# Will this change to a Trainium2 kernel pass its check?

The kernel runs 3 model parts in a row (vitl, musicgen, llama1b) on the 8 cores of one Trainium2 chip. It is written with Tile and Bass and kept as a source tree under src/, which a build step joins into one file. The check builds it, runs it in the instruction-level simulator with the race detector on, and compares the outputs with a reference. The source before the change passes.

## The change

~~~diff
--- a/src/llama1b/config.py
+++ b/src/llama1b/config.py
@@ -4,6 +4,7 @@
 MINE = 24
 SENDERS = 4
 PAIRS = 4
-PIECES = 2
+HT = 8
+CHUNKS = 4
 OUT = 256
 
--- a/src/llama1b/down.py
+++ b/src/llama1b/down.py
@@ -1,26 +1,54 @@
 from src.common import exchange, rank0
-from src.common.dims import P
+from src.common.dims import HALF, P
 from src.common.order import whole
-from src.llama1b.config import L, OUT, PIECES, ROWS, SENDERS
-def run(k):
-    nc, w, (sliced, mm, out) = k.nc, k.stream.w[L + "w_down"], k.s_heads[:3]
-    ps = k.banks.f(6)[:ROWS, :OUT]
-    done = {(sliced, 1): whole(k.rawAll), (mm, 1): whole(*k.hidAll, *w.pieces, k.ident, k.raw), (out, 1): whole(k.lown, k.banks.t[6])}
+from src.llama1b.config import CHUNKS, HT, L, OUT, ROWS
+def shares(k):
+    nc, w, (mm, even, odd) = k.nc, k.stream.w[L + "w_down"], k.s_heads[:3]
+    bank = lambda n: k.banks.f(n)[:ROWS, :]
+    hid = lambda m: k.hid[m // 2][:, m % 2 * ROWS : (m % 2 + 1) * ROWS]
+    done = {(mm, CHUNKS): whole(*k.hid, *w.pieces, k.selected, k.hi)}
+    for n in range(CHUNKS):
+        done[(even if n % 2 == 0 else odd, n // 2 + 1)] = whole(k.lpart[n], k.banks.t[n])
+    def products(n, first, last):
+        for m in range(first, last):
+            one = nc.tensor.matmul(bank(n), hid(m), w.at(m)[:, HALF * n : HALF * (n + 1)], start=False, stop=m == HT - 1)
+        if last == HT:
+            one.then_inc(mm, 1)
     with k.tc.tile_critical(name="llama_down", done=done):
-        nc.gpsimd.tensor_copy(k.raw[:].rearrange("p b (r t) -> p b r t", r=SENDERS), k.rawAll[:, :SENDERS, :].rearrange("p r (b t) -> p b r t", b=2)).then_inc(sliced, 1)
-        nc.tensor.wait_ge(sliced, 1)
-        for b in range(2):
-            nc.tensor.matmul(ps[:, b * P : (b + 1) * P], k.raw[:, b, :], k.ident[:], start=b == 0, stop=False, skip_group_check=True)
-        for g in range(PIECES):
+        for n in range(CHUNKS):
+            nc.tensor.matmul(bank(n), k.selected[:, n % 2, :ROWS], k.hi[:], start=True, stop=False)
+        for n in range(2):
+            products(n, 0, HT - 2)
+        for n in range(CHUNKS):
+            products(n, HT - 2 if n < 2 else 0, HT)
+            out, src = k.lpart[n][:], bank(n).rearrange("p (s f) -> p s f", s=8)
+            if n % 2:
+                nc.scalar.wait_ge(mm, n + 1)
+                nc.scalar.copy(out, src).then_inc(odd, 1)
+            else:
+                nc.vector.wait_ge(mm, n + 1)
+                nc.vector.tensor_copy(out, src).then_inc(even, 1)
+def opened(k):
+    return exchange.opened(k, [t[:] for t in k.lparts])
+def send(k, cc):
+    for n in range(CHUNKS):
+        exchange.scatter(cc, n, k.lparts[n][:], k.lpart[n][:])
+def total(k):
+    nc, (mm, out) = k.nc, k.s_mlp[:2]
+    width = OUT // CHUNKS
+    ps = k.banks.f(4)[:ROWS, :OUT]
+    done = {(mm, 1): whole(*k.lparts, k.ident), (out, 1): whole(k.lown, k.banks.t[4])}
+    with k.tc.tile_critical(name="llama_total", done=done):
+        for n in range(CHUNKS):
             for r in range(8):
-                for i in range(4):
-                    last = (g, r, i) == (PIECES - 1, 7, 3)
-                    one = nc.tensor.matmul(ps, k.hidAll[g][:, r, i * ROWS : (i + 1) * ROWS], w.at(8 * r + 4 * g + i), start=False, stop=last, skip_group_check=True)
+                one = nc.tensor.matmul(ps[:, width * n : width * (n + 1)], k.ident[:ROWS, :ROWS], k.lparts[n][:, r, :], start=r == 0, stop=r == 7)
         one.then_inc(mm, 1)
         nc.vector.wait_ge(mm, 1)
         nc.vector.tensor_copy(k.lown[:], ps).then_inc(out, 1)
 def store(k):
     with exchange.opened(k, [k.lall[:]]) as cc:
         rank0.send(k, cc, [[k.lall[:, r, :]] for r in range(8)], [k.lown[:]])
-    k.nc.sync.dma_start(out=k.outs[2].rearrange("p (r f) -> p r f", r=8), in_=k.lall[:])
+    out = k.outs[2].rearrange("p (n r f) -> p n r f", n=CHUNKS, r=8)
+    for n in range(CHUNKS):
+        k.nc.sync.dma_start(out=out[:, n], in_=k.lall[:, :, OUT // CHUNKS * n : OUT // CHUNKS * (n + 1)])
 
--- a/src/llama1b/gate_up.py
+++ b/src/llama1b/gate_up.py
@@ -1,14 +1,14 @@
-from src.common import exchange, warm
+from src.common import warm
 from src.common.dims import ACT, ALU, KT, P
 from src.common.order import whole
-from src.llama1b.config import L, PAIRS, PIECES, ROWS, SENDERS
+from src.llama1b.config import L, PAIRS, ROWS, SENDERS
 def run(k):
     nc, w, (mm, silu, hid) = k.nc, k.stream.w, k.s_attend[:3]
     weights = w[L + "w_gate"], w[L + "w_up"]
     tokens = lambda kt: k.uAll[:, :SENDERS, kt, :]
     used = [p for x in weights for p in x.pieces[: KT // x.step]]
     pair = lambda g: k.banks.f(4 + g % 2)[:, : 4 * ROWS].rearrange("p (i t) -> p i t", i=4)
-    done = {(mm, PAIRS): whole(k.uAll, *used) + warm.spun(k), (silu, PAIRS): []} | {(hid, 2 * g + 2): whole(k.hid[g]) for g in range(PIECES)}
+    done = {(mm, PAIRS): whole(k.uAll, *used) + warm.spun(k), (silu, PAIRS): []} | {(hid, g + 1): whole(k.hid[g]) for g in range(PAIRS)}
     done[(hid, PAIRS)] += whole(*k.silu, *k.banks.t[4:6])
     with k.tc.tile_critical(name="llama_gate_up", done=done):
         warm.spin(k, 12)
@@ -27,10 +27,5 @@
                 nc.scalar.wait_ge(hid, g - 1)
             nc.scalar.activation(k.silu[g % 2][:], pair(g)[:, 0:2, :], ACT.Silu).then_inc(silu, 1)
             nc.vector.wait_ge(silu, g + 1)
-            nc.vector.tensor_tensor(k.hid[g // 2][:].rearrange("p (i t) -> p i t", i=4)[:, g % 2 * 2 : g % 2 * 2 + 2, :], pair(g)[:, 2:4, :], k.silu[g % 2][:], ALU.mult).then_inc(hid, 1)
-def opened(k):
-    return exchange.opened(k, [t[:] for t in k.hidAll])
-def send(k, cc):
-    for g in range(PIECES):
-        exchange.gather(cc, g, k.hidAll[g][:], k.hid[g][:])
+            nc.vector.tensor_tensor(k.hid[g][:].rearrange("p (i t) -> p i t", i=2), pair(g)[:, 2:4, :], k.silu[g % 2][:], ALU.mult).then_inc(hid, 1)
 
--- a/src/llama1b/plan.py
+++ b/src/llama1b/plan.py
@@ -1,16 +1,15 @@
 from src.common.dims import F32, KT, P
-from src.llama1b.config import MINE, OUT, PIECES, ROWS
+from src.llama1b.config import CHUNKS, MINE, OUT, PAIRS, ROWS
 def place(k):
     ar = k.arena
     k.uOwn = ar.place("uOwn", [P, KT, MINE])
-    k.rawOwn = ar.place("rawOwn", [P, 8, 2 * MINE])
     at = ar.mid
     k.uAll = ar.place("uAll", [P, 8, KT, MINE], offset=at)
-    k.rawAll = ar.place("rawAll", [P, 8, 2 * MINE], offset=at + 3072)
-    k.raw = ar.place("raw", [P, 2, ROWS], offset=at + 3840)
-    k.silu = [ar.place(f"silu{i}", [P, 2, ROWS], F32, offset=at + 4224 + 768 * i) for i in range(2)]
-    k.hid = [ar.place(f"hid{g}", [P, 4 * ROWS], offset=at + 5760 + 768 * g) for g in range(PIECES)]
-    k.hidAll = [ar.place(f"hidAll{g}", [P, 8, 4 * ROWS], offset=ar.big + 6144 * g) for g in range(PIECES)]
+    k.silu = [ar.place(f"silu{i}", [P, 2, ROWS], F32, offset=at + 3072 + 768 * i) for i in range(2)]
+    k.hid = [ar.place(f"hid{g}", [P, 2 * ROWS], offset=at + 4608 + 384 * g) for g in range(PAIRS)]
+    at, width = ar.big, OUT // CHUNKS
+    k.lpart = [ar.place(f"lpart{n}", [ROWS, 8, width], offset=at + 1024 * n) for n in range(CHUNKS)]
+    k.lparts = [ar.place(f"lparts{n}", [ROWS, 8, width], offset=at + 4096 + 1024 * n) for n in range(CHUNKS)]
     k.lown = ar.place("lown", [ROWS, OUT], offset=ar.wide)
     k.lall = ar.place("lall", [ROWS, 8, OUT])
 
--- /dev/null
+++ b/src/llama1b/residual.py
@@ -0,0 +1,19 @@
+from concourse import bass
+from src.common.dims import ALU, P
+from src.common.order import whole
+from src.llama1b.config import MINE
+def place(k):
+    k.selected = k.arena.place("selected", [P, 2, 8 * MINE])
+    k.odd_rows = k.arena.place("odd_rows", [P, 2, MINE], offset=k.arena.mid)
+def build(k, pid):
+    pool, made = k.nc.gpsimd, k.s_rows
+    with k.tc.tile_critical(name="llama_residual", done={(made, 4): whole(k.odd_rows), (made, 6): whole(k.selected)}):
+        pool.memset(k.odd_rows[:], 0.0).then_inc(made, 1)
+        pool.memset(k.selected[:], 0.0).then_inc(made, 1)
+        for c in range(2):
+            pool.wait_ge(made, c + 2)
+            pool.affine_select(k.odd_rows[:, c, :], k.odd_rows[:, c, :], pattern=[[-2, MINE]], channel_multiplier=1, base=-64 * c - 1, compare_op=ALU.not_equal, fill=1.0).then_inc(made, 1)
+        pool.wait_ge(made, 4)
+        for c in range(2):
+            pool.tensor_copy(k.selected[:, c, bass.ds(pid * MINE, MINE)], k.odd_rows[:, c, :]).then_inc(made, 1)
+
--- a/src/llama1b/rows.py
+++ b/src/llama1b/rows.py
@@ -1,14 +1,13 @@
 from src.common import exchange, fold, rownorm, warm
 from src.common.dims import ACT, ALU, HALF, KT, OWN, P, PAD
 from src.common.order import whole
-from src.llama1b.config import MINE
 def run(k):
     nc, v, ready, hi, y = k.nc, k.nc.vector, k.s_fold, k.s_pair[0], k.banks.f(rownorm.Y)
-    st, root, scaled, turn, out, raw = k.s_norm
+    st, root, scaled, turn, out, _ = k.s_norm
     column = lambda i, n=1: k.stats[:, i : i + n]
     done = {(ready, 1): whole(*k.parts, k.lo), (hi, 1): whole(k.hi), (st, 6): whole(k.st6, k.swap), (root, 2): whole(k.eps_rms)}
-    done |= {(scaled, 1): whole(k.stats, k.root, k.banks.t[rownorm.Y]), (turn, 2): whole(k.hn) + warm.spun(k)}
-    done |= {(out, 2): whole(k.uOwn, k.banks.t[2]), (raw, 4): whole(k.rawOwn, k.banks.t[3])}
+    done |= {(scaled, 1): whole(k.stats, k.root, k.banks.t[rownorm.Y]), (turn, 1): whole(k.hn) + warm.spun(k)}
+    done |= {(out, 2): whole(k.uOwn, k.banks.t[2])}
     with k.tc.tile_critical(name="llama_rows", done=done):
         nc.scalar.preload_act_table_set(rownorm.TABLE)
         fold.rows(k, [k.hi, k.lo], None, ready, 10)
@@ -33,24 +32,16 @@
         v.wait_ge(hi, 1)
         v.wait_ge(root, 2)
         v.tensor_scalar(k.hn[:], y, k.root[:], None, ALU.mult).then_inc(scaled, 1)
-        turned = [k.banks.h(2 + i)[:, :HALF].rearrange("p (j r) -> p j r", j=4) for i in range(2)]
-        for i, (rows, sem) in enumerate(((k.hn, scaled), (k.hi, hi))):
-            nc.tensor.wait_ge(sem, 1)
-            for j in range(4):
-                one = nc.tensor.transpose(turned[i][:, j, :], rows[:, j * P : (j + 1) * P], k.ident[:])
-            one.then_inc(turn, 1)
-        odd = lambda i, c: turned[i][:, :, PAD * c + 1 : PAD * c + OWN : 2]
+        turned = k.banks.h(2)[:, :HALF].rearrange("p (j r) -> p j r", j=4)
+        nc.tensor.wait_ge(scaled, 1)
+        for j in range(4):
+            one = nc.tensor.transpose(turned[:, j, :], k.hn[:, j * P : (j + 1) * P], k.ident[:])
+        one.then_inc(turn, 1)
         v.wait_ge(turn, 1)
         for c in range(2):
-            v.tensor_copy(k.uOwn[:, 4 * c : 4 * c + 4, :], odd(0, c)).then_inc(out, 1)
-        v.wait_ge(turn, 2)
-        for c in range(2):
-            for twice in range(2):
-                at = 4 * twice + 2 * c
-                v.tensor_copy(k.rawOwn[:, at : at + 2, :].rearrange("p s (b t) -> p (s b) t", b=2), odd(1, c)).then_inc(raw, 1)
+            v.tensor_copy(k.uOwn[:, 4 * c : 4 * c + 4, :], turned[:, :, PAD * c + 1 : PAD * c + OWN : 2]).then_inc(out, 1)
 def opened(k):
-    return exchange.opened(k, [exchange.flat(k.uAll), k.rawAll[:]])
+    return exchange.opened(k, [exchange.flat(k.uAll)])
 def send(k, cc):
     exchange.gather(cc, 0, exchange.flat(k.uAll), exchange.flat(k.uOwn))
-    exchange.scatter(cc, 1, k.rawAll[:], k.rawOwn[:])
 
--- a/src/main.py
+++ b/src/main.py
@@ -5,9 +5,9 @@
 def input_shard_spec():
     spec = {}
     for name in ("vitl_w_q", "vitl_w_k", "vitl_w_v", "vitl_w_up", "musicgen_w_q", "musicgen_w_k", "musicgen_w_v", "musicgen_w_ck", "musicgen_w_cv",
-                 "musicgen_w_up", "llama1b_w_gate", "llama1b_w_up", "llama1b_w_down"):
+                 "musicgen_w_up", "llama1b_w_gate", "llama1b_w_up"):
         spec[name] = COLS
-    for name in ("vitl_w_down", "musicgen_w_down"):
+    for name in ("vitl_w_down", "musicgen_w_down", "llama1b_w_down"):
         spec[name] = ROWS
     for name in ("vitl_b_q", "vitl_b_k", "vitl_b_v", "vitl_b_up"):
         spec[name] = (EVERYONE,)
--- a/src/schedule.py
+++ b/src/schedule.py
@@ -1,7 +1,7 @@
 from src import weights
 from src.common import affine, consts, heads, mlp, outproj, rownorm, rows_out, selfattn, vectors
 from src.common.stream import Stream
-from src.llama1b import combine, down, gate_up
+from src.llama1b import combine, down, gate_up, residual
 from src.llama1b import plan as llama_plan
 from src.llama1b import rows as llama_rows
 from src.musicgen import blocks as musicgen
@@ -23,6 +23,7 @@
     finish.place(k)
     musicgen_plan.place(k)
     llama_plan.place(k)
+    residual.place(k)
     rows_out.place(k)
     k.stream = Stream(k)
     k.go, k.s_pool = k.sems("stream", "go pool")
@@ -41,7 +42,7 @@
     consts.build(k)
     load(weights.START[:1])
     vectors.load(k, vectors.REST, k.nc.sync, k.s_kept)
-    inputs.rows(k)
+    residual.build(k, inputs.rows(k))
     load(weights.START[1:])
     load(weights.VITL_OUT, (k.go, 2))
     load(weights.VITL_FEED_FORWARD, (k.go, 3))
@@ -82,12 +83,13 @@
         llama_rows.run(k)
         llama_rows.send(k, cc)
     rows_out.keep(k)
-    with gate_up.opened(k) as cc:
-        gate_up.run(k)
-        gate_up.send(k, cc)
     rows_out.send(k, 1)
     rows_out.store(k, 0)
     rows_out.store(k, 1)
-    down.run(k)
+    with down.opened(k) as cc:
+        gate_up.run(k)
+        down.shares(k)
+        down.send(k, cc)
+    down.total(k)
     down.store(k)
 
--- a/src/vitl/inputs.py
+++ b/src/vitl/inputs.py
@@ -23,4 +23,5 @@
         sync.dma_start(out=k.mem[:], in_=k.ins["musicgen_mem"][:, :]).then_inc(mem, 16)
         for i, name in enumerate(("b_o", "b_down")):
             sync.dma_start(out=k.bias_rows[32 * i : 32 * i + 1, :], in_=k.ins[L + name].rearrange("(a f) -> a f", a=1)).then_inc(mem, 16)
+    return pid
 
~~~

## Review

The diff adds residual.build with a semaphore k.s_rows, waits on counts 2, 3 and 4, and takes s_heads and s_mlp slices in down.py. Which lines of src/ define and use s_rows, s_heads, s_mlp, s_attend and s_norm, so that the counts in the new code can be compared with other increments?

~~~text
$ grep -rnE 's_rows|s_heads|s_mlp|s_attend|s_norm|inputs\.rows|llama1b_w_down|w_down' src
src/main.py:8:                 "musicgen_w_up", "llama1b_w_gate", "llama1b_w_up", "llama1b_w_down"):
src/main.py:10:    for name in ("vitl_w_down", "musicgen_w_down"):
src/vitl/norm_in.py:10:    nc, xs, (st, root, norm, turn) = k.nc, k.xs, k.s_mlp[:4]
src/vitl/norm_in.py:38:    nc, (even, odd) = k.nc, k.s_mlp[4:6]
src/vitl/inputs.py:13:    pool, sync, clear, came, mem = k.nc.gpsimd, k.nc.sync, k.s_pair[0], k.s_pool, k.s_rows
src/vitl/inputs.py:15:    done = {(clear, 2): whole(k.mixR), (came, 32): whole(k.own), (mem, 48): whole(k.bias_rows, k.mem)}
src/vitl/inputs.py:25:            sync.dma_start(out=k.bias_rows[32 * i : 32 * i + 1, :], in_=k.ins[L + name].rearrange("(a f) -> a f", a=1)).then_inc(mem, 16)
src/vitl/plan.py:8:    k.bias_rows = ar.place("bias_rows", [33, D])
src/vitl/finish.py:6:    done = {(k.s_fold, 1): whole(*k.parts, k.bias_rows, k.ones, k.lo)}
src/vitl/finish.py:10:        fold.rows(k, [k.hi, k.lo], k.bias_rows[32:33, :], k.s_fold, 6)
src/vitl/blocks.py:28:        outproj.run(k, L + "out", k.stream.w[L + "w_o"], mix_lhs(k), [k.mixR, k.own, k.bias_rows], [k.own], k.bias_rows[0:1, :], (5, 14), True, ACT.Sigmoid)
src/musicgen/cross.py:7:    nc, w, (clear, mm, out) = k.nc, k.stream.w[L + "w_cq"], k.s_mlp[:3]
src/musicgen/cross.py:25:    nc, (score, low, exp, total, norm, turn, even, odd, mixed, out) = k.nc, k.s_attend
src/musicgen/source.py:8:    turned, copied, mm, out = k.s_mlp[:4]
src/schedule.py:44:    inputs.rows(k)
src/common/selfattn.py:12:    k.s_attend = k.sems("attend", "score low exp total norm turn even odd mix out")
src/common/selfattn.py:15:    score, low, exp, total, norm, turn, even, odd, mixed, out = k.s_attend
src/common/mlp.py:14:    k.s_mlp = k.sems("mlp", "up sig hid down even odd clear")
src/common/mlp.py:20:    nc, banks, (up, sig, hid, down, even, odd, clear) = k.nc, k.banks, k.s_mlp
src/common/mlp.py:21:    w_up, w_down = k.stream.w[layer + "w_up"], k.stream.w[layer + "w_down"]
src/common/mlp.py:22:    done = {(up, HT): whole(*w_up.pieces, *reads) + warm.spun(k), (hid, HT): whole(*banks.t[0:4], k.hid_bias[0]), (down, KT): whole(*w_down.pieces, k.hidT), (clear, PIECES): whole(*k.parts)}
src/common/mlp.py:52:            mm = nc.tensor.matmul(high[n], w_down.at(m)[:, i * P : (i + 1) * P], k.hidT[:, m, :], start=m == 0, stop=m == HT - 1)
src/common/vectors.py:28:    nc, (halves, rows), cols, (turned, copied) = k.nc, k.vec_rows[i], k.cols[i], k.s_norm[:2]
src/common/outproj.py:5:    (k.s_rows,) = k.sems("outproj", "rows")
src/common/outproj.py:7:    nc, rows, y = k.nc, k.s_rows, k.banks.f(rownorm.Y)
src/common/heads.py:9:    k.s_heads = k.sems("heads", "mm q k v")
src/common/heads.py:11:    nc, w, (mm, q, kk, v) = k.nc, k.stream.w, k.s_heads
src/common/rownorm.py:13:    k.s_norm = k.sems("norm", "st root left turn out raw")
src/common/rownorm.py:28:    nc, v, y, (st, root, left, turn, out, _) = k.nc, k.nc.vector, k.banks.f(Y), k.s_norm
src/common/rownorm.py:61:    st, root, left, turn, out, _ = k.s_norm
src/common/rownorm.py:68:    nc.scalar.wait_ge(k.s_norm[2], 1)
src/weights.py:4:HEADS, OUT, FEED_FORWARD = (("w_q", 1), ("w_k", 1), ("w_v", 1)), ("w_o", 4), (("w_up", 2), ("w_down", 2))
src/weights.py:14:MUSICGEN_FEED_FORWARD = named(LLAMA, ("w_up", 8, 7, 8), ("w_down", 8, 0, 5))
src/weights.py:15:LLAMA_ROWS = named(LLAMA, ("w_down", 8, 5, 8))
src/llama1b/down.py:6:    nc, w, (sliced, mm, out) = k.nc, k.stream.w[L + "w_down"], k.s_heads[:3]
src/llama1b/rows.py:7:    st, root, scaled, turn, out, raw = k.s_norm
src/llama1b/combine.py:6:    nc, (scaled, added) = k.nc, k.s_heads[2:]
src/llama1b/gate_up.py:6:    nc, w, (mm, silu, hid) = k.nc, k.stream.w, k.s_attend[:3]
~~~

The grep answered: k.s_rows is created at outproj.py:5 and is also mem in vitl/inputs.py:13, with (mem, 48) at line 15, directly before residual.build uses it as made. In inputs.rows, who increments and who waits, is every wait for mem explicit or left to the critical's end, and on which engine does pid live?

~~~text
$ cat -n src/vitl/inputs.py | sed -n '1,30p'
1	from concourse import bass
2	from src.common import rownorm
3	from src.common.dims import HALF, OWN, P, PAD
4	from src.common.order import whole
5	from src.vitl.config import L
6	def positions(k):
7	    came = k.stream.sem[4:7]
8	    with k.tc.tile_critical(name="vitl_x", done={(s, 16): whole(k.xs[t]) for t, s in enumerate(came)}):
9	        for t in range(3):
10	            k.nc.sync.dma_start(out=k.xs[t][:], in_=k.ins[L + "x"][t * P : (t + 1) * P, :]).then_inc(came[t], 16)
11	        k.nc.scalar.preload_act_table_set(rownorm.TABLE)
12	def rows(k):
13	    pool, sync, clear, came, mem = k.nc.gpsimd, k.nc.sync, k.s_pair[0], k.s_pool, k.s_rows
14	    pid = pool.partition_id()
15	    done = {(clear, 2): whole(k.mixR), (came, 32): whole(k.own), (mem, 48): whole(k.bias_rows, k.mem)}
16	    with k.tc.tile_critical(name="vitl_inputs", done=done):
17	        pool.memset(k.own[:], 0.0).then_inc(clear, 1)
18	        pool.memset(k.mixR[:, 8 * OWN :], 0.0).then_inc(clear, 1)
19	        pool.wait_ge(clear, 2)
20	        for c in range(2):
21	            own = k.ins[L + "x"][bass.ds(pid * OWN, OWN), HALF * c : HALF * (c + 1)]
22	            pool.dma_start(out=k.own[PAD * c : PAD * c + OWN, :], in_=own).then_inc(came, 16)
23	        sync.dma_start(out=k.mem[:], in_=k.ins["musicgen_mem"][:, :]).then_inc(mem, 16)
24	        for i, name in enumerate(("b_o", "b_down")):
25	            sync.dma_start(out=k.bias_rows[32 * i : 32 * i + 1, :], in_=k.ins[L + name].rearrange("(a f) -> a f", a=1)).then_inc(mem, 16)
~~~

Lines 13-25 answered: sync raises mem by three DMAs of 16, no wait for mem stands in rows, and pid lives on gpsimd. The first hazard from this is that residual.build reuses the semaphore while those DMAs may be in flight. Where is tile_critical defined, and where are its done semaphores cleared or waited for between criticals?

~~~text
$ grep -rnE 'tile_critical|critical_done|done_sem|sem_clear|clear_sem|\bdone\b.*(sem|Sem)' lib/concourse
(library or docs, not printed)
~~~

The lib grep pointed to tile_rust.pyi lines 849-854 for the definition and the done argument, but did not show where the semaphores are cleared. What do lines 840-900 say about how the done semaphores are cleared before reuse and what orders two criticals on the same semaphore?

~~~text
$ cat -n lib/concourse/tile_rust.pyi | sed -n '845,905p'
(library or docs, not printed)
~~~

Lines 849-855 of tile_rust.pyi gave the signature with the optional done dictionary and did not show how its semaphores are cleared. Where do the docs describe the done entries of a critical, with their semaphores' reset, reuse and ordering?

~~~text
$ grep -rnE 'done=|tile_critical.*(semaphore|clear|zero)|semaphore.*(reuse|cleared|zeroed|reset)' docs
(library or docs, not printed)
~~~

The docs grep pointed to 02-tile.md lines 118-173: line 147 lets sections share a semaphore, since each listed value is counted from where its own section begins. What do lines 135-175 require for a section that shares a semaphore with an earlier section, as k.s_rows now is?

~~~text
$ cat -n docs/trainium-docs/programming-models/02-tile.md | sed -n '135,178p'
(library or docs, not printed)
~~~

Lines 147-168 answered: a listed value starts from its own section's beginning, and an increment made on this core holds until the count of the section before is full, so sharing k.s_rows with mem is allowed. But a listed value must be true, and (made, 4) lists odd_rows, which the diff's two copies still read at increments 5 and 6. Since down.py takes k.s_heads from heads.py:9, does heads.py place or write tiles over arena.mid, where odd_rows lies?

~~~text
$ cat -n src/common/heads.py | sed -n '1,50p'
1	from src.common.dims import ACT, ALU, KT, P, TOK
2	from src.common import warm
3	from src.common.order import whole
4	TILES = TOK // P
5	def place(k):
6	    ar, at = k.arena, k.arena.mid
7	    k.qT, k.kT = ar.place("qT", [P, TOK], offset=at), ar.place("kT", [P, TOK], offset=at + 768)
8	    k.v = ar.place("v", [P, TILES, P], offset=at + 1536)
9	    k.s_heads = k.sems("heads", "mm q k v")
10	def project(k, layer, rhs, lhs, reads, bias, spins=0, go=False):
11	    nc, w, (mm, q, kk, v) = k.nc, k.stream.w, k.s_heads
12	    banks = [k.banks.f(i)[:, :TOK] for i in range(3)]
13	    names = [layer + n for n in ("w_q", "w_k", "w_v")]
14	    done = {(mm, 3): whole(*reads, *(p for n in names for p in w[n].pieces)) + (warm.spun(k) if spins else [])}
15	    done |= {(s, 1): whole(t, k.banks.t[i]) for i, (s, t) in enumerate(((q, k.qT), (kk, k.kT), (v, k.v)))}
16	    with k.tc.tile_critical(name=layer + "qkv", done=done):
17	        warm.spin(k, spins)
18	        for kt in range(KT):
19	            for i in range(2):
20	                one = nc.tensor.matmul(banks[i], w[names[i]].at(kt), rhs(kt), start=kt == 0, stop=kt == KT - 1)
21	                if kt == KT - 1:
22	                    one.then_inc(mm, 1)
23	                elif go and kt == i == 0:
24	                    one.then_inc(k.go, 1)
25	        for t in range(TILES):
26	            for kt in range(KT):
27	                one = nc.tensor.matmul(banks[2][:, t * P : (t + 1) * P], lhs(kt, t), w[names[2]].at(kt), start=kt == 0, stop=kt == KT - 1)
28	        one.then_inc(mm, 1)
29	        nc.vector.wait_ge(mm, 1)
30	        nc.vector.tensor_scalar(k.qT[:], banks[0], bias[0], 0.125, ALU.add, ALU.mult).then_inc(q, 1)
31	        nc.scalar.wait_ge(mm, 2)
32	        nc.scalar.activation(k.kT[:], banks[1], ACT.Identity, bias=bias[1]).then_inc(kk, 1)
33	        nc.scalar.wait_ge(mm, 3)
34	        nc.scalar.copy(k.v[:].rearrange("p t c -> p (t c)"), banks[2]).then_inc(v, 1)
~~~

Heads.py answered: qT lies at arena.mid (line 7), 768 bytes for kT's offset, over odd_rows, and vector writes it at line 30, where the wait written in the body is for mm. For odd_rows Tile goes by the listed 4, and the copies count 5 and 6. Open hazards: that race; the lpart and bank reuse; the shared s_heads counts. In schedule.py, what stands between residual.build and the first qkv, and which engine loads weights.START[1:]?

~~~text
$ cat -n src/schedule.py | sed -n '12,91p'
12	from src.vitl import finish, inputs, norm_in
13	from src.vitl import plan as vitl_plan
14	def place(k):
15	    k.col, k.cols, k.vec_rows = {}, [], []
16	    vitl_plan.place(k)
17	    rownorm.place(k)
18	    heads.place(k)
19	    selfattn.place(k)
20	    outproj.place(k)
21	    affine.place(k)
22	    mlp.place(k)
23	    finish.place(k)
24	    musicgen_plan.place(k)
25	    llama_plan.place(k)
26	    rows_out.place(k)
27	    k.stream = Stream(k)
28	    k.go, k.s_pool = k.sems("stream", "go pool")
29	def run(k):
30	    place(k)
31	    with k.tc.manual_schedule():
32	        start(k)
33	        vitl_layer(k)
34	        musicgen_layer(k)
35	        llama_layer(k)
36	def start(k):
37	    load = k.stream.load
38	    inputs.positions(k)
39	    load(weights.FIRST)
40	    vectors.load(k, vectors.FIRST, k.nc.scalar, k.stream.sem[7])
41	    consts.build(k)
42	    load(weights.START[:1])
43	    vectors.load(k, vectors.REST, k.nc.sync, k.s_kept)
44	    inputs.rows(k)
45	    load(weights.START[1:])
46	    load(weights.VITL_OUT, (k.go, 2))
47	    load(weights.VITL_FEED_FORWARD, (k.go, 3))
48	    load(weights.VITL_FINISH, (k.go, 4))
49	    norm_in.run(k)
50	    vectors.turn(k, 0, (0, 1))
51	    norm_in.gains(k)
52	def vitl_layer(k):
53	    vitl.attention(k)
54	    vectors.turn(k, 1, (4, 5))
55	    source.run(k)
56	    vitl.feed_forward_gains(k)
57	    vitl.output(k)
58	    vitl.feed_forward(k)
59	    musicgen.head_gains(k)
60	    with vitl.opened_h(k) as cc:
61	        finish.run(k)
62	        vitl.gather_h(k, cc)
63	    rows_out.keep(k)
64	    k.stream.load(weights.MUSICGEN_HEADS, (k.go, 5))
65	def musicgen_layer(k):
66	    musicgen.attention(k)
67	    musicgen.query_gains(k)
68	    k.stream.load(weights.MUSICGEN_OUT, (k.go, 6))
69	    musicgen.output(k)
70	    cross.queries(k)
71	    k.stream.load(weights.MUSICGEN_FEED_FORWARD, (k.go, 7))
72	    cross.attend(k)
73	    musicgen.cross_output(k)
74	    musicgen.feed_forward_gains(k)
75	    tiles = [(name, kt) for name in ("w_gate", "w_up") for kt in range(8)]
76	    combine.run(k, tiles[:11])
77	    musicgen.feed_forward(k)
78	    combine.run(k, tiles[11:])
79	    k.stream.load(weights.LLAMA_ROWS, (k.go, 8))
80	def llama_layer(k):
81	    with llama_rows.opened(k) as cc:
82	        llama_rows.run(k)
83	        llama_rows.send(k, cc)
84	    rows_out.keep(k)
85	    with gate_up.opened(k) as cc:
86	        gate_up.run(k)
87	        gate_up.send(k, cc)
88	    rows_out.send(k, 1)
89	    rows_out.store(k, 0)
90	    rows_out.store(k, 1)
91	    down.run(k)
~~~

Schedule.py answered for the order: norm_in.run, vectors.turn and norm_in.gains stand between residual.build and vitl.attention under manual_schedule, and loads of START[1:] follow it; their engine was not shown. Which lines of src/ issue on gpsimd or use arena.mid, big or wide, so that any path ordering the odd_rows copies before qT can be found?

~~~text
$ grep -rnE 'gpsimd|s_pool|\.mid\b|\.big\b|\.wide\b|k\.go\b' src
src/vitl/norm_in.py:34:                        mm.then_inc(k.go, 1)
src/vitl/inputs.py:13:    pool, sync, clear, came, mem = k.nc.gpsimd, k.nc.sync, k.s_pair[0], k.s_pool, k.s_rows
src/vitl/plan.py:4:    k.xs = [ar.place(f"xs{t}", [P, D], offset=ar.big + 2 * D * t) for t in range(3)]
src/vitl/plan.py:5:    k.hT = [ar.place(f"hT{kt}", [P, TOK], offset=ar.big + 6144 + 768 * kt) for kt in range(KT)]
src/vitl/plan.py:7:    k.own = ar.place("own", [P, HALF], offset=ar.wide + 7168)
src/musicgen/cross.py:11:            nc.gpsimd.memset(k.cq[g][:], 0.0).then_inc(clear, 1)
src/musicgen/cross.py:12:        nc.gpsimd.memset(k.cmix[:], 0.0).then_inc(clear, 1)
src/musicgen/plan.py:5:    at = ar.wide
src/musicgen/plan.py:9:    at = ar.mid
src/musicgen/blocks.py:13:            k.nc.gpsimd.tensor_copy(out, k.hAll[:, :, kt, :]).then_inc(moved, 1)
src/schedule.py:28:    k.go, k.s_pool = k.sems("stream", "go pool")
src/schedule.py:46:    load(weights.VITL_OUT, (k.go, 2))
src/schedule.py:47:    load(weights.VITL_FEED_FORWARD, (k.go, 3))
src/schedule.py:48:    load(weights.VITL_FINISH, (k.go, 4))
src/schedule.py:64:    k.stream.load(weights.MUSICGEN_HEADS, (k.go, 5))
src/schedule.py:68:    k.stream.load(weights.MUSICGEN_OUT, (k.go, 6))
src/schedule.py:71:    k.stream.load(weights.MUSICGEN_FEED_FORWARD, (k.go, 7))
src/schedule.py:79:    k.stream.load(weights.LLAMA_ROWS, (k.go, 8))
src/common/selfattn.py:7:    ar, at = k.arena, k.arena.mid
src/common/arena.py:7:        self.big = base
src/common/arena.py:8:        self.mid = self.big + BIG
src/common/arena.py:9:        self.wide = self.mid + MID
src/common/arena.py:10:        self.ring = self.wide + WIDE
src/common/rows_out.py:6:    k.rows_sent = k.arena.place("rows_sent", [P, HALF], offset=k.arena.wide + 6144)
src/common/mlp.py:9:    k.sig = [ar.place(f"sig{i}", [P, TOK], F32, offset=ar.mid + 1536 * i) for i in range(2)]
src/common/mlp.py:10:    k.hidT = ar.place("hidT", [P, HT, TOK], offset=ar.mid + 3072)
src/common/mlp.py:11:    k.part = [ar.place(f"part{g}", [P, 8, 4 * OWN], offset=ar.big + 3072 * g) for g in range(PIECES)]
src/common/mlp.py:12:    k.parts = [ar.place(f"parts{g}", [P, 8 * 4 * OWN + PAD - OWN], offset=ar.big + 6144 + 3136 * g) for g in range(PIECES)]
src/common/mlp.py:35:                mm.then_inc(k.go, 1)
src/common/mlp.py:57:            nc.gpsimd.memset(k.parts[g][:, 8 * 4 * OWN :], 0.0).then_inc(clear, 1)
src/common/consts.py:8:    ar, pool = k.arena, k.nc.gpsimd
src/common/vectors.py:11:    at = k.arena.wide + 4096 + 1536 * i
src/common/fold.py:15:                        one.then_inc(k.go, 1)
src/common/outproj.py:17:                    one.then_inc(k.go, 1)
src/common/heads.py:6:    ar, at = k.arena, k.arena.mid
src/common/heads.py:24:                    one.then_inc(k.go, 1)
src/llama1b/down.py:10:        nc.gpsimd.tensor_copy(k.raw[:].rearrange("p b (r t) -> p b r t", r=SENDERS), k.rawAll[:, :SENDERS, :].rearrange("p r (b t) -> p b r t", b=2)).then_inc(sliced, 1)
src/llama1b/plan.py:7:    at = ar.mid
src/llama1b/plan.py:13:    k.hidAll = [ar.place(f"hidAll{g}", [P, 8, 4 * ROWS], offset=ar.big + 6144 * g) for g in range(PIECES)]
src/llama1b/plan.py:14:    k.lown = ar.place("lown", [ROWS, OUT], offset=ar.wide)
(41 lines in all)
~~~

Of 41 matching lines 40 were printed: none shows gpsimd in norm_in.py, vectors.py or heads.py, where a line after residual.build could let Pool signal vector before qT; one line is unseen. Stream.py shows no gpsimd line. Which engine do the loads use there, and does w.at for llama1b_w_down follow a ROWS shard of eight 2048-wide tiles?

~~~text
$ cat -n src/common/stream.py | sed -n '1,60p'
1	from src.common.arena import RING
2	from src.common.dims import P
3	from src.common.order import whole
4	SLOTS = 8
5	def k_rows(name, src):
6	    if name.endswith(("_w_ck", "_w_cv")):
7	        view = src.rearrange("(p a) n -> p a n", p=P)
8	        return lambda kt, n: view[:, kt : kt + n, :]
9	    if src.shape[0] == 1024 and name.endswith(("_w_q", "_w_k", "_w_v", "_w_cq", "_w_up")):
10	        view = src.rearrange("(c p j) n -> p c (j n)", c=2, j=4)
11	        cols = src.shape[1]
12	        return lambda kt, n: view if n == 8 else view[:, kt // 4, kt % 4 * cols : (kt % 4 + n) * cols]
13	    view = src.rearrange("(a p) n -> p a n", p=P)
14	    return lambda kt, n: view[:, kt : kt + n, :]
15	class Weight:
16	    def __init__(self, step, cols):
17	        self.step, self.cols, self.by_index = step, cols, {}
18	    @property
19	    def pieces(self):
20	        return [self.by_index[i] for i in sorted(self.by_index)]
21	    def piece(self, kt):
22	        return self.by_index[kt // self.step]
23	    def at(self, kt):
24	        return self.piece(kt)[:, kt % self.step, :]
25	class Stream:
26	    def __init__(self, k):
27	        self.k, self.at, self.n, self.w = k, 0, 0, {}
28	        self.sem = k.sems("stream", " ".join(f"s{i}" for i in range(SLOTS)))
29	    def load(self, plan, hold=None):
30	        nc, done, count = self.k.nc, {}, [0] * SLOTS
31	        with self.k.tc.tile_critical(name="stream", done=done):
32	            if hold is not None:
33	                nc.sync.wait_ge(*hold)
34	            for name, pieces, *some in plan:
35	                src = self.k.ins[name]
36	                kts, cols = src.shape[0] // P, src.shape[1]
37	                step = kts // pieces
38	                rows = k_rows(name, src)
39	                w = self.w.setdefault(name, Weight(step, cols))
40	                for i in range(*some or (0, pieces)):
41	                    size = step * cols * 2
42	                    if self.at + size > RING:
43	                        self.at = 0
44	                    t = self.k.arena.place(f"{name}_{i}", [P, step, cols], offset=self.k.arena.ring + self.at)
45	                    self.at += size
46	                    s = self.n % SLOTS
47	                    if count[s]:
48	                        nc.sync.wait_ge(self.sem[s], 16 * count[s])
49	                    source = rows(i * step, step)
50	                    out = t[:] if tuple(source.shape) == tuple(t.shape) else t[:].rearrange("p (c j) n -> p c (j n)", c=step // 4) if step == 8 else t[:].rearrange("p j n -> p (j n)")
51	                    nc.sync.dma_start(out=out, in_=source).then_inc(self.sem[s], 16)
52	                    count[s] += 1
53	                    done[(self.sem[s], 16 * count[s])] = whole(t)
54	                    self.n += 1
55	                    w.by_index[i] = t
~~~

Stream.py answered: line 51 issues the loads on sync, not on Pool, and lines 36-38 give eight pieces of 2048 columns for the ROWS shard. The odd_rows copies remain unordered with qT. Down.py now scatters four transfers, where gate_up.py gathered two: does exchange.py have a slot and semaphore for transfers 2 and 3?

~~~text
$ cat -n src/common/exchange.py | sed -n '1,50p'
1	from src.common.dims import CORES
2	GROUP = [list(range(CORES))]
3	def opened(k, outs, stream=None):
4	    return k.tc.collective(replica_groups=GROUP, shared_outs=outs, sems=len(outs), stream=stream)
5	def gather(cc, i, every, mine, pattern="R p f -> S p R f"):
6	    inc = cc.remote_dma_broadcast_einops(every, mine, remote_sem=cc.sems[i], repeat=pattern)
7	    cc.wait_inc(cc.sems[i], inc, acquire=[every])
8	def scatter(cc, i, got, mine, pattern="R p S f -> S p R f"):
9	    inc = cc.remote_dma_broadcast_einops(got, mine, remote_sem=cc.sems[i], rearrange=pattern)
10	    cc.wait_inc(cc.sems[i], inc, acquire=[got])
11	def flat(t):
12	    return t[:].rearrange("p r k t -> p r (k t)") if len(t.shape) == 4 else t[:].rearrange("p k t -> p (k t)")
~~~

Exchange.py answered: line 4 takes sems=len(outs), so four lparts give four semaphores, and line 9 sends transfer i on cc.sems[i]. The odd_rows hazard stays open only in how it is judged, because the copies likely run long before qT is written. What do the docs say of the race detector: does it require an order by waits, or only look at simulated times?

~~~text
$ grep -rnE '[Rr]ace detect|detect_race|happens.before|vector clock.*race' docs
(library or docs, not printed)
~~~

The docs lines did not show a time-only judgement. The odd_rows reads at made 5 and 6 against vector's qT write at heads.py:30 are therefore weighed as the decisive hazard. Does the check on the changed kernel report a data race there?

## Verdict

1. The change adds residual.build, whose Pool copies read odd_rows into selected, shards w_down by rows and scatters four partial sums.
2. The old code had no odd_rows. The new tile lies at arena.mid, where heads.py:6-7 places qT, so its bytes are shared.
3. Two tensors that alloc_sbuf_tensor_at puts on common bytes under unlike names are aliases, unless the kernel builds its own SBTensorHandle for one: outside a body and at section edges Tile treats a use of one as clashing with a use of the other, and with done a later clash with a listed tile waits for that tile's value (02-tile.md, lines 153-154), which has to be true (line 168). odd_rows and qT are likely such a pair. residual.py lists odd_rows at (made, 4), the second affine_select, but the two copies still read it and raise made to 5 and 6. Only selected is listed at 6.
4. Vector writes qT at heads.py:30 behind mm. Tile adds a wait for made 4 only. Stream loads go out on sync (stream.py:51), and the grep printed no gpsimd line in norm_in.py, vectors.py or heads.py. One matching line stayed unseen. Nothing that was read orders the copies before qT.
5. Sharing k.s_rows with mem (inputs.py:13-25) is closed: each listed value is counted from its own section's beginning, and an increment made on this core holds until the count of the section before is full.
6. Closed too: exchange.py:4 gives one semaphore per lpart.
7. Open: arena room (arena.place was not read), bank use in warm.spin, bf16 rounding of lpart, and and whether the detector counts a wide time gap; it likely judges by waits.
8. The risk in 3 and 4 weighs most, and likely comes out as a data race on qT.

Forecast: data race.

## The check

~~~text
tile_stack_vitl_musicgen_llama1b.py: 39 modules, 1243 lines
E   concourse.bass_interp.WorkerRaceCondition: Worker process crashed during simulation: 1 (exit code 1), 2 (exit code 1), 3 (exit code 1), 4 (exit code 1), 5 (exit code 1), 6 (exit code 1), 7 (exit code 1), 8 (exit code 1)
E   Worker 1 raised bass_rust.RaceCondition: Single-core race (core 0)
E   WRITE(timed_kernel/qT_120) without proper synchronization with prior op READ(timed_kernel/odd_rows_171) which is Pool instruction #23, but this WRITE is only synchronized with Pool instructions through #22.
E   Prior Instruction I-293 :  PL TensorCopy out=[dt.bfloat16@timed_kernel/selected_170_set:R[Pool_tmp_6110][[384, 128], [1, 24]]] in=[dt.bfloat16@timed_kernel/odd_rows_171_set:[[48, 128], [1, 24]]]  update:S[outproj_rows]++1 layer=timed_kernel
E   Current Instruction I-533 : DVE TensorScalarPtr wait:S[outproj_rows]>=52 out=[dt.bfloat16@timed_kernel/qT_120_set:[[384, 128], [1, 384]]] in=[dt.float32@bank0_set:[[512, 128], [1, 384]], dt.float32@timed_kernel/cols0_197_set+16:[[19, 128], [1, 1]], 0.125] op0=AluOpType.add reverse0=False op1=AluOpType.mult reverse1=False apply_transpose=False is_tensor_scalar_addr=False is_scalar_tensor_tensor=False is_tensor_tensor_scan=False negate_second_output=False  update:S[heads_q]++1 layer=timed_kernel
E   Prior READ AP: PhysicalAccessPattern(ap=[[48, 128], [1, 24]], offset=0, dtype=dt.bfloat16, dynamic_ap_info=None, memref='timed_kernel/odd_rows_171', memsetref='timed_kernel/odd_rows_171_set', shape_register=None, bass_ap=None)
E   Current WRITE AP: PhysicalAccessPattern(ap=[[384, 128], [1, 384]], offset=0, dtype=dt.bfloat16, dynamic_ap_info=None, memref='timed_kernel/qT_120', memsetref='timed_kernel/qT_120_set', shape_register=None, bass_ap=None)
E   Shadow view of prior READ:200
E   Shadow view of current WRITE:227
E   Prior Instruction Traceback:
E     File "test_sim_stack_vitl_musicgen_llama1b.py", line 1161, in test_tile_stack_vitl_musicgen_llama1b
E       _rtest()
E     File "test_sim_stack_vitl_musicgen_llama1b.py", line 867, in test_tile_stack_vitl_musicgen_llama1b
E       _ret = tile_stack_vitl_musicgen_llama1b_kernel(tc, ins, outs)
E     File "src/main.py:16, in tile_stack_vitl_musicgen_llama1b_kernel
E       schedule__run(common_context__Kernel(tc, ins, outs))
E     File "src/schedule.py:33, in schedule__run
E       schedule__start(k)
E     File "src/schedule.py:45, in schedule__start
E       llama1b_residual__build(k, vitl_inputs__rows(k))
E     File "src/llama1b/residual.py:18, in llama1b_residual__build
E       pool.tensor_copy(k.selected[:, c, llama1b_residual__bass.ds(pid * llama1b_config__MINE, llama1b_config__MINE)], k.odd_rows[:, c, :]).then_inc(made, 1)
E   Current Instruction Traceback:
E     File "test_sim_stack_vitl_musicgen_llama1b.py", line 1161, in test_tile_stack_vitl_musicgen_llama1b
E       _rtest()
E     File "test_sim_stack_vitl_musicgen_llama1b.py", line 867, in test_tile_stack_vitl_musicgen_llama1b
E       _ret = tile_stack_vitl_musicgen_llama1b_kernel(tc, ins, outs)
E     File "src/main.py:16, in tile_stack_vitl_musicgen_llama1b_kernel
E       schedule__run(common_context__Kernel(tc, ins, outs))
E     File "src/schedule.py:34, in schedule__run
E       schedule__vitl_layer(k)
E     File "src/schedule.py:54, in schedule__vitl_layer
E       vitl_blocks__attention(k)
E     File "src/vitl/blocks.py:23, in vitl_blocks__attention
E       common_heads__project(k, vitl_config__L, lambda kt: k.hT[kt][:], lhs, [*k.hT, k.cols[0]], (common_vectors__vec(k, vitl_config__L + "b_q"), common_vectors__vec(k, vitl_config__L + "b_k")))
E     File "src/common/heads.py:30, in common_heads__project
E       nc.vector.tensor_scalar(k.qT[:], banks[0], bias[0], 0.125, common_dims__ALU.add, common_dims__ALU.mult).then_inc(q, 1)
E   caused by RuntimeError: in instruction I-533: OpDebugInfo(OpDebugInfoData { op_name: None, tensorizer_id: None, filename: Some("tile_stack_vitl_musicgen_llama1b.py"), lineno: Some(361), bass_funcname: Some("common_heads__project"), kernel_name: Some("test_tile_stack_vitl_musicgen_llama1b:timed_kernel"), 
E   (The other workers' errors are in this exception's `raised`, and on stderr.)
1 failed
~~~

## Finding the cause

The check reported a RaceCondition between the READ of odd_rows at residual.py:18 and the WRITE of qT at heads.py:30, whose wait is outproj_rows at least 52. That is the 48 of inputs.py:15 plus the listed 4. Does listing odd_rows at 6, after its last reader, make the changed kernel pass?

The message names vector's write of qT (heads.py:30) against Pool's read of odd_rows (residual.py:18). Both tiles lie at arena.mid (residual.py:7, heads.py:6-7), and the wait in the message follows the value that done lists for odd_rows. The done dictionary at residual.py:10 says that odd_rows is finished at made 4. The counts are two memsets (1, 2), two affine_selects (3, 4) and two copies out of odd_rows (5, 6). The semaphore k.s_rows entered the section at 48 from inputs.py:15, so qT's write waits for 48 + 4 = 52, while the copies end at 53 and 54. The detector saw the copy at Pool instruction 23 and a synchronization through 22. The change's (made, 4) entry set the race off.

~~~diff
--- a/src/llama1b/residual.py
+++ b/src/llama1b/residual.py
@@ -7,7 +7,7 @@
     k.odd_rows = k.arena.place("odd_rows", [P, 2, MINE], offset=k.arena.mid)
 def build(k, pid):
     pool, made = k.nc.gpsimd, k.s_rows
-    with k.tc.tile_critical(name="llama_residual", done={(made, 4): whole(k.odd_rows), (made, 6): whole(k.selected)}):
+    with k.tc.tile_critical(name="llama_residual", done={(made, 6): whole(k.odd_rows, k.selected)}):
         pool.memset(k.odd_rows[:], 0.0).then_inc(made, 1)
         pool.memset(k.selected[:], 0.0).then_inc(made, 1)
         for c in range(2):
~~~

The wait of qT's write likely becomes outproj_rows at least 54, which covers both copies, and the race on odd_rows is gone. The rest of the change likely passes, though arena.place and the rounding of lpart were not checked by reading.

~~~text
tile_stack_vitl_musicgen_llama1b.py: 39 modules, 1243 lines
Relative error of output 0 in the simulator: 3.785e-03
Relative error of output 1 in the simulator: 5.756e-03
Relative error of output 2 in the simulator: 6.960e-03
1 passed
~~~

## Why

In src/llama1b/residual.py the tile odd_rows lies at arena.mid, where src/common/heads.py places qT. The section raises made, which is k.s_rows, six times: two memsets, two affine_selects, then two copies that read odd_rows. Its done entry listed odd_rows at 4, before those copies. The section before it, in src/vitl/inputs.py, counts 48 on this semaphore, so vector's write of qT waited for outproj_rows at least 52, and the check raised RaceCondition against the copy, Pool instruction 23, with synchronization only through 22. Listing odd_rows at 6, the sole edit, made the check pass, which isolates that entry as the cause. In these runs, a done value reached before a tile's last readers left a later write on its bytes unordered with a reader, while the value reached at the last reader held.

Read before the verdict: src/vitl/inputs.py:1-30, lib/concourse/tile_rust.pyi:845-905, docs/trainium-docs/programming-models/02-tile.md:135-178, src/common/heads.py:1-50, src/schedule.py:12-91, src/common/stream.py:1-60, src/common/exchange.py:1-50.
